# Will this change to a Trainium2 kernel pass its check?

The kernel runs 4 model parts in a row (aimv2, gmlpb, mamba370, rnnt) on the 8 cores of one Trainium2 chip. It is written with Tile and Bass and kept as a source tree under src/, which a build step joins into one file. The check builds it, runs it in the instruction-level simulator with the race detector on, and compares the outputs with a reference. The source before the change passes.

## The change

~~~diff
--- a/src/aimv2/attention.py
+++ b/src/aimv2/attention.py
@@ -1,43 +1,74 @@
-from src.aimv2.config import CHUNKS, E, PARTS, SCALE, T, TILES
+from src.aimv2.config import CHUNKS, E, SCALE, T, TILES
 from src.common.arena import BF16
 from src.common.env import ACT, ALU, AX
 from src.common.tokens import A, B0, C0
-def owner_view(mix, part, tile):
+HALF = TILES // 2
+def owner_view(mix, tile):
     t0 = 128 * tile
     n, col, t0 = (64, 0, t0) if t0 < B0 else (32, A, t0 - B0) if t0 < C0 else (64, 0, t0 - C0)
     return mix[:, t0 // n : (t0 + 128) // n, col : col + n]
-class Attention:
-    def __init__(self, env, qkv):
-        self.env, self.qkv, self.n = env, qkv, 0
-    def run(self, part, mix, banks):
-        for i in PARTS[part][1]:
-            self.block(i, owner_view(mix, part, i), *banks[self.n % len(banks)])
-            self.n += 1
-        return mix
-    def block(self, i, out, s_bank, t_bank):
-        env, nc, qkv, ident = self.env, self.env.nc, self.qkv, self.env.consts.ident
-        s = env.bank(s_bank, [128, 1536])
+class Block:
+    def __init__(self, env, qkv, mix, i, s_bank, t_banks):
+        self.env, self.qkv, self.i, self.out = env, qkv, i, owner_view(mix, i)
+        self.s_bank, self.t_banks = s_bank, t_banks
+    def scores(self):
+        env, nc, qkv = self.env, self.env.nc, self.qkv
+        self.s, st = env.bank(self.s_bank, [128, 1536]), env.tile("att_s")
+        self.top, self.bias, self.total, self.inv = (st[:, j : j + 1] for j in range(4))
         for t0, n in CHUNKS:
-            nc.tensor.matmul(s[:, t0 : t0 + n], qkv.qT[:, 128 * i : 128 * i + 128], qkv.kT[:, t0 : t0 + n], start=True, stop=True)
-        st = env.tile("att_s")
-        top, bias, total, inv = (st[:, j : j + 1] for j in range(4))
-        nc.vector.tensor_reduce(out=top, in_=s[:, :T], axis=AX.X, op=ALU.max)
-        nc.vector.tensor_scalar(out=bias, in0=top, scalar1=-SCALE, scalar2=None, op0=ALU.mult)
-        p, pt = env.tile("att_p"), env.tile("att_pt")
-        nc.scalar.activation(out=p[:], in_=s[:, :T], func=ACT.Exp, bias=bias, scale=SCALE, accum_out=total)
-        nc.vector.reciprocal(out=inv, in_=total)
-        half = TILES // 2
-        for h in range(2):
-            ps = env.bank(t_bank, [128, half, 128], BF16)
-            for j in range(half):
-                nc.tensor.transpose(out=ps[:, j, :], in_=p[:, 128 * (half * h + j) : 128 * (half * h + j + 1)], identity=ident[:])
-            (nc.scalar.copy if h == 0 else nc.vector.tensor_copy)(out=pt[:, half * h : half * h + half, :], in_=ps[:])
-        o = env.bank(s_bank + 2, [128, E])
+            nc.tensor.matmul(self.s[:, t0 : t0 + n], qkv.qT[:, 128 * self.i : 128 * self.i + 128], qkv.kT[:, t0 : t0 + n], start=True, stop=True)
+    def top_of_row(self):
+        nc = self.env.nc
+        nc.vector.tensor_reduce(out=self.top, in_=self.s[:, :T], axis=AX.X, op=ALU.max)
+        nc.vector.tensor_scalar(out=self.bias, in0=self.top, scalar1=-SCALE, scalar2=None, op0=ALU.mult)
+    def exp(self):
+        self.p, self.pt = self.env.tile("att_p"), self.env.tile("att_pt")
+        self.env.nc.scalar.activation(out=self.p[:], in_=self.s[:, :T], func=ACT.Exp, bias=self.bias, scale=SCALE, accum_out=self.total)
+    def turn(self, h):
+        nc, ps = self.env.nc, self.env.bank(self.t_banks[h], [128, HALF, 128], BF16)
+        for j in range(HALF):
+            nc.tensor.transpose(out=ps[:, j, :], in_=self.p[:, 128 * (HALF * h + j) : 128 * (HALF * h + j + 1)], identity=self.env.consts.ident[:])
+        (nc.vector.tensor_copy if h else nc.scalar.copy)(out=self.pt[:, HALF * h : HALF * h + HALF, :], in_=ps[:])
+    def values(self):
+        env, nc = self.env, self.env.nc
+        o, self.o = env.bank(self.s_bank + 2, [128, E]), env.tile("att_o")
         for j in range(TILES):
-            nc.tensor.matmul(o[:], pt[:, j, :], qkv.v[:, j, :], start=j == 0, stop=j == TILES - 1)
-        scaled = env.tile("att_o")
-        nc.vector.tensor_scalar(out=scaled[:], in0=o[:], scalar1=inv, scalar2=None, op0=ALU.mult)
-        ps = env.bank(t_bank, [128, 128], BF16)
-        nc.tensor.transpose(out=ps[:], in_=scaled[:], identity=ident[:])
-        nc.scalar.copy(out=out, in_=ps[:].rearrange("p (c n) -> p c n", c=out.shape[1]))
+            nc.tensor.matmul(o[:], self.pt[:, j, :], self.qkv.v[:, j, :], start=j == 0, stop=j == TILES - 1)
+        nc.vector.reciprocal(out=self.inv, in_=self.total)
+        nc.vector.tensor_scalar(out=self.o[:], in0=o[:], scalar1=self.inv, scalar2=None, op0=ALU.mult)
+    def emit(self):
+        ps = self.env.bank(self.t_banks[0], [128, 128], BF16)
+        self.env.nc.tensor.transpose(out=ps[:], in_=self.o[:], identity=self.env.consts.ident[:])
+        self.env.nc.scalar.copy(out=self.out, in_=ps[:].rearrange("p (c n) -> p c n", c=self.out.shape[1]))
+def pipelined(env, qkv, mix, tiles):
+    blocks = [Block(env, qkv, mix, i, 3 * (n % 2), (6, 7)) for n, i in enumerate(tiles)]
+    blocks[0].scores()
+    blocks[0].top_of_row()
+    for n, b in enumerate(blocks):
+        b.exp()
+        if n + 1 < len(blocks):
+            blocks[n + 1].scores()
+            blocks[n + 1].top_of_row()
+        if n:
+            blocks[n - 1].emit()
+        b.turn(0)
+        b.turn(1)
+        b.values()
+    blocks[-1].emit()
+def in_background(env, qkv, mix, tiles):
+    for i in tiles:
+        b = Block(env, qkv, mix, i, 4, (7, 7))
+        b.scores()
+        b.top_of_row()
+        yield
+        b.exp()
+        yield
+        b.turn(0)
+        yield
+        b.turn(1)
+        yield
+        b.values()
+        yield
+        b.emit()
+        yield
 
--- a/src/aimv2/mlp.py
+++ b/src/aimv2/mlp.py
@@ -1,13 +1,21 @@
 from src.aimv2.config import DK, GROUP, HT, LOADS
 from src.common.env import ACT, ALU
+from src.common.tables import EXP_TANH, use
 N = 96
+def silu_times(env, out, tmp, gate, up):
+    nc = env.nc
+    use(env, EXP_TANH)
+    nc.scalar.activation(out=tmp, in_=gate, func=ACT.Tanh, scale=0.5)
+    nc.vector.scalar_tensor_tensor(out=tmp, in0=tmp, scalar=1.0, in1=gate, op0=ALU.add, op1=ALU.mult)
+    nc.vector.scalar_tensor_tensor(out=out, in0=tmp, scalar=0.5, in1=up, op0=ALU.mult, op1=ALU.mult)
 class Mlp:
     def __init__(self, env):
         self.env, self.w, self.down = env, [], {}
-    def load_up(self):
+    def load_up(self, first, last):
         env = self.env
         src = [env.ins[f"aimv2_w_{n}"].rearrange("(k p) h -> p k h", p=128) for n in ("gate", "up")]
-        for i, (m0, n) in enumerate(LOADS):
+        for i in range(first, last):
+            m0, n = LOADS[i]
             w = env.tile(f"w_gu{i}")
             for j in range(2):
                 env.stream.load(w[:, j], src[j][:, :, 128 * m0 : 128 * (m0 + n)])
@@ -28,10 +36,10 @@
                     w, m = self.w[m0 + i]
                     for k in range(DK):
                         nc.tensor.matmul(ps[:, j, i, :], w[:, j, k, 128 * m : 128 * m + 128], h2[:, k, :], start=k == 0, stop=k == DK - 1)
-            act = env.tile("act_ab")
-            nc.scalar.activation(out=act[:], in_=ps[:, 0], func=ACT.Silu)
-            nc.vector.tensor_tensor(out=self.hid[:, m0 : m0 + GROUP, :], in0=act[:], in1=ps[:, 1], op=ALU.mult)
-            self.accumulate(acc, 0, range(m0, m0 + GROUP))
+            silu_times(env, self.hid[:, m0 : m0 + GROUP, :], env.tile("act_ab")[:], ps[:, 0], ps[:, 1])
+            if m0:
+                self.accumulate(acc, 0, range(m0 - GROUP, m0))
+        self.accumulate(acc, 0, range(HT - GROUP, HT))
         self.close(acc, 0)
         return self.y0T
     def accumulate(self, acc, half, tiles):
--- a/src/aimv2/mlp_tp.py
+++ b/src/aimv2/mlp_tp.py
@@ -1,7 +1,8 @@
 from concourse import bass
 from src.aimv2.config import DK, TP, TP_TILES
+from src.aimv2.mlp import silu_times
 from src.common.arena import BF16
-from src.common.env import ACT, ALU
+from src.common.env import ALU
 from src.common.exchange import exchange
 from src.common.tokens import C, CORES
 def mlp_tp(env, x2, h2):
@@ -20,8 +21,7 @@
             for k in range(DK):
                 nc.tensor.matmul(ps[j][:n], w[:, j, k, h0 : h0 + n], flat[:, :, k, :], start=k == 0, stop=k == DK - 1)
         act = env.tile("act_c")
-        nc.scalar.activation(out=act[:n], in_=ps[0][:n].rearrange("p r c -> p (r c)"), func=ACT.Silu)
-        nc.vector.tensor_tensor(out=hid[:n, m, :], in0=act[:n], in1=ps[1][:n].rearrange("p r c -> p (r c)"), op=ALU.mult)
+        silu_times(env, hid[:n, m, :], act[:n], *(p[:n].rearrange("p r c -> p (r c)") for p in ps))
     banks = env.banks([6, 7])
     for d in range(DK):
         ps = banks.tile([128, CORES, C])
--- a/src/aimv2/norm_in.py
+++ b/src/aimv2/norm_in.py
@@ -3,23 +3,30 @@
 from src.common.arena import BF16
 from src.common.env import ACT, ALU
 from src.common.norms import rsqrt
+from src.common.tables import LOG_EXP, use
 from src.common.tokens import A, B, B0, C, C0
 def norm_in(env, qkv):
     nc, x, banks = env.nc, env.ins["aimv2_x"], env.banks([0, 1])
+    tiles = [env.tile("x") for _ in range(TILES)]
     for i in range(TILES):
-        xt = env.tile("x")
-        env.stream.load(xt[:], x[128 * i : 128 * i + 128, :])
-        if i == 1:
-            qkv.load()
-        sq, rs, xn = env.tile("x_sq"), env.tile("x_rs"), env.tile("xn")
-        nc.scalar.activation(out=sq[:], in_=xt[:], func=ACT.Square, accum_out=rs[:])
+        env.stream.load(tiles[i][:], x[128 * i : 128 * i + 128, :])
+        if i in (1, 3, 5):
+            qkv.load("kvq"[i // 2])
+    use(env, LOG_EXP)
+    for i in range(0, TILES, 2):
+        sq, rs = env.tile("x_sq"), env.tile("x_rs")
+        for j in range(2):
+            nc.scalar.activation(out=sq[:], in_=tiles[i + j][:], func=ACT.Square, accum_out=rs[:, j : j + 1])
         rsqrt(env, rs[:], rs[:], 1.0 / D)
-        nc.vector.tensor_scalar(out=xn[:], in0=xt[:], scalar1=rs[:], scalar2=None, op0=ALU.mult)
-        ps = banks.tile([128, DK, 128], BF16)
-        for k in range(DK):
-            nc.tensor.transpose(out=ps[:, k, :], in_=xn[:, 128 * k : 128 * k + 128], identity=env.consts.ident[:])
-        nc.vector.tensor_copy(out=qkv.hT[:, :, 128 * i : 128 * i + 128], in_=ps[:])
-        qkv.after_tile(i)
+        xn = [env.tile("xn") for _ in range(2)]
+        for j in range(2):
+            nc.vector.tensor_scalar(out=xn[j][:], in0=tiles[i + j][:], scalar1=rs[:, j : j + 1], scalar2=None, op0=ALU.mult)
+        for j in range(2):
+            ps = banks.tile([128, DK, 128], BF16)
+            for k in range(DK):
+                nc.tensor.transpose(out=ps[:, k, :], in_=xn[j][:, 128 * k : 128 * k + 128], identity=env.consts.ident[:])
+            nc.vector.tensor_copy(out=qkv.hT[:, :, 128 * (i + j) : 128 * (i + j + 1)], in_=ps[:])
+        qkv.after_tile(i + 1)
 def own_x(env, part):
     nc, x, pid = env.nc, env.ins["aimv2_x"], env.pid
     rows = PARTS[part][0]
--- a/src/aimv2/plan.py
+++ b/src/aimv2/plan.py
@@ -3,10 +3,10 @@
 from src.common.arena import BF16, F32, Buf
 def bufs():
     b = {
-        "x": Buf([128, 1024], BF16, "a_norm", "a_norm", 4),
-        "xn": Buf([128, 1024], BF16, "a_norm", "a_norm", 3),
+        "x": Buf([128, 1024], BF16, "a_norm", "a_norm", 10),
+        "xn": Buf([128, 1024], BF16, "a_norm", "a_norm", 4),
         "x_sq": Buf([128, 1024], BF16, "a_norm", "a_norm", 2),
-        "x_rs": Buf([128, 1], F32, "a_norm", "a_norm", 4),
+        "x_rs": Buf([128, 2], F32, "a_norm", "a_norm", 4),
         "hT": Buf([128, DK, T], BF16, "a_norm", "a_att"),
         "w_qkv": Buf([128, 3, DK, E], BF16, "start", "a_att"),
         "qT": Buf([128, T], BF16, "a_qkv", "c_att"),
@@ -20,12 +20,12 @@
         "w_dn0": Buf([128, HT, 512], BF16, "a_att2", "a_mlp"),
         "w_dn1": Buf([128, HT, 512], BF16, "a_mlp", "a_rest"),
         "hid_ab": Buf([128, HT, 96], BF16, "a_mlp", "a_rest"),
-        "act_ab": Buf([128, 2, 96], BF16, "a_mlp", "a_mlp", 3),
+        "act_ab": Buf([128, 2, 96], F32, "a_mlp", "a_mlp", 3),
         "y0_ab": Buf([96, 1024], BF16, "a_rest", "g_out"),
         "w_guC": Buf([128, 2, DK, 352], BF16, "c_att", "c_up"),
         "w_dnC": Buf([128, 3, 1024], BF16, "c_att", "c_down"),
         "h2_c_all": Buf([128, DK, 512], BF16, "c_up", "c_up"),
-        "act_c": Buf([128, 512], BF16, "c_up", "c_up", 2),
+        "act_c": Buf([128, 512], F32, "c_up", "c_up", 2),
         "hid_c": Buf([128, 3, 512], BF16, "c_up", "c_down"),
         "part_c": Buf([128, 8, DK, 64], BF16, "c_down", "c_down"),
         "sums_c": Buf([128, 8, DK, 64], BF16, "c_down", "c_down"),
--- a/src/aimv2/qkv.py
+++ b/src/aimv2/qkv.py
@@ -6,18 +6,17 @@
         self.hT, self.w = env.tile("hT"), env.tile("w_qkv")
         self.qT, self.kT, self.v = (env.tile(n) for n in ("qT", "kT", "v"))
         self.banks = env.banks([2, 3, 4, 5])
-    def load(self):
-        env = self.env
-        for j, key in ((1, "k"), (2, "v"), (0, "q")):
-            env.stream.load(self.w[:, j], env.ins[f"aimv2_w_{key}"].rearrange("(k p) e -> p k e", p=128))
-            for k in range(DK):
-                env.nc.vector.tensor_scalar(out=self.w[:, j, k, :], in0=self.w[:, j, k, :], scalar1=self.vec.col("g_a", k), scalar2=None, op0=ALU.mult)
+    def load(self, key):
+        self.env.stream.load(self.w[:, "qkv".index(key)], self.env.ins[f"aimv2_w_{key}"].rearrange("(k p) e -> p k e", p=128))
+    def fold(self, j):
+        for k in range(DK):
+            self.env.nc.vector.tensor_scalar(out=self.w[:, j, k, :], in0=self.w[:, j, k, :], scalar1=self.vec.col("g_a", k), scalar2=None, op0=ALU.mult)
     def project(self, j, dst, t0, n):
         env, nc = self.env, self.env.nc
         ps = self.banks.tile([128, 512])
         for k in range(DK):
             nc.tensor.matmul(ps[:, :n], self.w[:, j, k, :], self.hT[:, k, t0 : t0 + n], start=k == 0, stop=k == DK - 1)
-        nc.scalar.copy(out=dst[:, t0 : t0 + n], in_=ps[:, :n])
+        nc.vector.tensor_copy(out=dst[:, t0 : t0 + n], in_=ps[:, :n])
     def value(self, tiles):
         nc, ps = self.env.nc, self.banks.tile([128, 4, E])
         for c, i in enumerate(tiles):
@@ -27,6 +26,9 @@
     def after_tile(self, i):
         for t0, n in CHUNKS:
             if 128 * (i + 1) == t0 + n:
+                if t0 == 0:
+                    for j in (1, 2, 0):
+                        self.fold(j)
                 self.project(1, self.kT, t0, n)
                 self.value(range(t0 // 128, (t0 + n) // 128))
                 if t0 < 768:
--- a/src/aimv2/stages.py
+++ b/src/aimv2/stages.py
@@ -1,5 +1,5 @@
-from src.aimv2.attention import Attention
-from src.aimv2.config import E
+from src.aimv2.attention import in_background, pipelined
+from src.aimv2.config import PARTS
 from src.aimv2.emit import emit
 from src.aimv2.mlp import Mlp
 from src.aimv2.mlp_tp import mlp_tp
@@ -14,31 +14,32 @@
         self.vec = Vectors(env, "aimv2", [("g_a", ins["aimv2_g_a"], 128), ("g_m", ins["aimv2_g_m"], 128)], 7)
     def critical(self):
         env = self.env
-        qkv = Qkv(env, self.vec)
+        self.qkv = qkv = Qkv(env, self.vec)
         norm_in(env, qkv)
-        self.w_o = env.tile("w_o")
-        self.mlp = Mlp(env)
-        self.mlp.load_up()
+        self.w_o, self.mlp, mix = env.tile("w_o"), Mlp(env), env.tile("mix_ab")
+        self.mlp.load_up(0, 2)
         self.xT = {p: own_x(env, p) for p in ("ab", "c")}
         env.stream.load(self.w_o[:], env.ins["aimv2_w_o"].rearrange("(k p) d -> p k d", p=128))
-        self.att = Attention(env, qkv)
-        mix = self.att.run("ab", env.tile("mix_ab"), [(0, 6), (3, 7)])
+        self.mlp.load_up(2, 6)
+        self.mlp.load_down(0)
+        pipelined(env, qkv, mix, PARTS["ab"][1])
+        got = env.tile("got_ab")
+        exchange(env, [(got[:], mix[:])], rearrange="R p S k -> S p R k")
         qkv.query_c()
-        self.mlp.load_down(0)
-        x2, h2 = self.after_attention("ab", mix, [0, 1], 2, None)
+        env.background.add(self.background())
+        env.background.step(6)
+        x2, h2 = oproj(env, "ab", self.w_o, got, self.xT["ab"], self.vec, [0, 1], 2)
         env.y0T = self.mlp.run(h2, x2)
-    def after_attention(self, part, mix, banks, rms_bank, stream):
-        env = self.env
-        got = env.tile(f"got_{part}")
-        exchange(env, [(got[:], mix[:])], stream, rearrange="R p S k -> S p R k")
-        return oproj(env, part, self.w_o, got, self.xT[part], self.vec, banks, rms_bank)
     def rest(self):
         self.mlp.load_down(1)
         y0T = self.mlp.finish()
         self.env.y0_rows = emit(self.env, "ab", y0T, 3)
     def background(self):
-        env = self.env
-        mix = self.att.run("c", env.tile("mix_c"), [(4, 7)])
-        x2, h2 = self.after_attention("c", mix, [4, 5], 6, "bg")
+        env, mix, got = self.env, self.env.tile("mix_c"), self.env.tile("got_c")
+        yield from in_background(env, self.qkv, mix, PARTS["c"][1])
+        exchange(env, [(got[:], mix[:])], "bg", rearrange="R p S k -> S p R k")
+        yield
+        x2, h2 = oproj(env, "c", self.w_o, got, self.xT["c"], self.vec, [4, 5], 6)
+        yield
         emit(env, "c", mlp_tp(env, x2, h2), 4)
 
--- /dev/null
+++ b/src/common/background.py
@@ -0,0 +1,18 @@
+class Background:
+    def __init__(self):
+        self.queue, self.done = [], 0
+    def add(self, gen):
+        self.queue.append(gen)
+    def step(self, n=1):
+        for _ in range(n):
+            while self.queue:
+                try:
+                    next(self.queue[0])
+                    self.done += 1
+                    break
+                except StopIteration:
+                    self.queue.pop(0)
+    def finish(self):
+        while self.queue:
+            self.step()
+
--- a/src/common/consts.py
+++ b/src/common/consts.py
@@ -7,14 +7,14 @@
     "ones": Buf([128, 128], BF16, "start", LAST),
     "tri": Buf([128, 512], BF16, "start", LAST),
     "causal": Buf([128, 128], F32, "start", LAST),
-    "half": Buf([128, 128], F32, "start", LAST),
+    "eps": Buf([128, 1], F32, "start", LAST),
 }
 class Consts:
     def __init__(self, env):
         nc = env.nc
         one = env.tile("one32")
-        self.half = env.tile("half")
-        nc.vector.memset(self.half[:], -0.5)
+        self.eps = env.tile("eps")
+        nc.vector.memset(self.eps[:], 1e-05)
         self.ident, self.ones, self.tri, self.causal = (env.tile(n) for n in ("ident", "ones", "tri", "causal"))
         nc.gpsimd.memset(one[:], 1.0)
         nc.gpsimd.affine_select(out=self.ident[:], in_=one[:, :128], pattern=[[-1, 128]], compare_op=ALU.is_equal, fill=0.0, base=0, channel_multiplier=1)
--- a/src/common/norms.py
+++ b/src/common/norms.py
@@ -1,10 +1,9 @@
 from src.common.env import ACT, ALU
-def log_exp_tables(env):
-    env.nc.scalar.preload_act_table_set("natural_log_exp_and_others")
+from src.common.tables import LOG_EXP, use
 def rsqrt(env, out, in_, scale):
-    nc, n = env.nc, in_.shape[-1]
-    nc.vector.tensor_scalar(out=out, in0=in_, scalar1=scale, scalar2=1e-05, op0=ALU.mult, op1=ALU.add)
-    nc.gpsimd.tensor_tensor(out=out, in0=out, in1=env.consts.half[: in_.shape[0], :n], op=ALU.pow)
+    use(env, LOG_EXP)
+    env.nc.scalar.activation(out=out, in_=in_, func=ACT.Ln, scale=scale, bias=env.consts.eps[: in_.shape[0], :])
+    env.nc.scalar.activation(out=out, in_=out, func=ACT.Exp, scale=-0.5)
 def rms_scale(env, ps, sq, rs, x, nk, size):
     nc = env.nc
     nc.scalar.activation(out=sq, in_=x, func=ACT.Square)
--- /dev/null
+++ b/src/common/tables.py
@@ -0,0 +1,7 @@
+LOG_EXP, EXP_TANH = "natural_log_exp_and_others", "exp_and_others"
+GELU, SILU, SIGMOID = "gelu_apprx_tanh_and_others", "silu_and_others", "sigmoid_and_others"
+def use(env, name):
+    if getattr(env, "act_table", None) != name:
+        env.act_table = name
+        env.nc.scalar.preload_act_table_set(name)
+
--- a/src/gmlpb/params.py
+++ b/src/gmlpb/params.py
@@ -42,7 +42,7 @@
             ps = env.bank(t % 2, [128, T], BF16)
             for s in range(TILES):
                 nc.tensor.transpose(out=ps[:, 128 * s : 128 * s + 128], in_=wp[:, s, 128 * t : 128 * t + 128], identity=env.consts.ident[:])
-            nc.any.tensor_copy(out=self.w_posT[:, t, :], in_=ps[:])
+            (nc.vector.tensor_copy if t % 2 else nc.scalar.copy)(out=self.w_posT[:, t, :], in_=ps[:])
     def outer(self):
         env = self.env
         self.w_out, self.b_out = env.tile("g_w_out"), env.tile("g_b_out")
--- a/src/gmlpb/project.py
+++ b/src/gmlpb/project.py
@@ -1,9 +1,11 @@
 from src.common.env import ACT
+from src.common.tables import GELU, use
 from src.common.tokens import A, B, B0, CORES
 from src.gmlpb.config import DK, MY, P, TILES
 def side_half(env, prm, h_all):
     nc, banks = env.nc, env.banks([0, 1, 2, 3])
     side, st = env.tile("g_side"), env.tile("g_st")
+    use(env, GELU)
     for t in range(TILES):
         ps = banks.tile([128, MY])
         for k in range(DK):
--- a/src/mamba370/conv.py
+++ b/src/mamba370/conv.py
@@ -1,7 +1,9 @@
 from src.common.env import ACT
+from src.common.tables import SILU, use
 from src.mamba370.config import T, TAPS
 def conv(env, prm, u):
     nc, banks = env.nc, env.banks([0, 1, 2, 3])
+    use(env, SILU)
     for c in (2, 3, 0, 1):
         ps = banks.tile([128, T])
         for j in range(TAPS):
--- a/src/mamba370/decay.py
+++ b/src/mamba370/decay.py
@@ -15,6 +15,6 @@
         ps = banks.tile([128, T])
         for a in range(TILES):
             nc.tensor.matmul(ps[:, 128 * a :], da[:, a, h : h + 1].to_broadcast([128, 128]), tri[:, : T - 128 * a], start=a == 0, stop=a == TILES - 1)
-        nc.any.tensor_copy(out=run_t[:, h, :], in_=ps[:])
+        (nc.vector.tensor_copy if h % 2 else nc.scalar.copy)(out=run_t[:, h, :], in_=ps[:])
     return run_t, run_r
 
--- a/src/mamba370/emit.py
+++ b/src/mamba370/emit.py
@@ -6,6 +6,6 @@
     nc, ps, y = env.nc, env.bank(0, [A, OUT // 128, 128], BF16), env.tile("y2")
     for d in range(OUT // 128):
         nc.tensor.transpose(out=ps[:, d, :], in_=y2T[:, d, :], identity=env.consts.ident[:])
-    nc.any.tensor_copy(out=y[:], in_=ps[:].rearrange("p k d -> p (k d)"))
+    nc.scalar.copy(out=y[:], in_=ps[:].rearrange("p k d -> p (k d)"))
     to_output(env, "y2", y, seq_rows(env.outs[2]))
 
--- a/src/mamba370/mix.py
+++ b/src/mamba370/mix.py
@@ -1,14 +1,16 @@
 from src.common.arena import BF16
 from src.common.env import ACT, ALU
+from src.common.tables import LOG_EXP, use
 from src.common.tokens import by_owner, seq_views
 from src.mamba370.config import E, MYH, T, TILES
 def mix_heads(env, prm, u, gate, dt, run_t, run_r):
     nc, ut = env.nc, u[:, :, 3:]
+    use(env, LOG_EXP)
     send, cb, vdt = (env.tile(f"m_{n}") for n in ("send", "cb", "vdt"))
     for b in range(TILES):
         ps, n = env.bank(2, [128, T]), T - 128 * b
         nc.tensor.matmul(ps[:, :n], ut[:, 2, 128 * b : 128 * b + 128], ut[:, 3, 128 * b :], start=True, stop=True)
-        nc.any.tensor_copy(out=cb[:, b, 128 * b :], in_=ps[:, :n])
+        (nc.vector.tensor_copy if b % 2 else nc.scalar.copy)(out=cb[:, b, 128 * b :], in_=ps[:, :n])
         ps = env.bank(3, [128, 2, 128], BF16)
         for c in range(2):
             nc.tensor.transpose(out=ps[:, c, :], in_=ut[:, c, 128 * b : 128 * b + 128], identity=env.consts.ident[:])
--- a/src/mamba370/project.py
+++ b/src/mamba370/project.py
@@ -1,4 +1,5 @@
 from src.common.env import ACT, ALU
+from src.common.tables import LOG_EXP, SILU, use
 from src.mamba370.config import COLS, DK, MYH, T, TILES
 def project(env, prm, h_all):
     nc, banks = env.nc, env.banks([0, 1, 2, 3])
@@ -16,6 +17,7 @@
         if c < 4:
             nc.vector.tensor_copy(out=u[:, c, 3:], in_=ps[:])
         else:
+            use(env, SILU)
             nc.scalar.activation(out=gate[:, c - 4, :], in_=ps[:], func=ACT.Silu)
     return u, gate, dt
 def softplus(env, out, in_, prm):
@@ -23,6 +25,7 @@
     x, e = env.tile("m_sp0"), env.tile("m_sp1")
     nc.vector.tensor_tensor(out=x[:], in0=in_, in1=prm.heads[:, 0:1, :].to_broadcast(shape), op=ALU.add)
     nc.vector.scalar_tensor_tensor(out=e[:], in0=x[:], scalar=-1.0, in1=x[:], op0=ALU.mult, op1=ALU.min)
+    use(env, LOG_EXP)
     nc.scalar.activation(out=e[:], in_=e[:], func=ACT.Exp)
     nc.scalar.activation(out=e[:], in_=e[:], func=ACT.Ln, bias=1.0)
     nc.vector.scalar_tensor_tensor(out=out, in0=x[:], scalar=0.0, in1=e[:], op0=ALU.max, op1=ALU.add)
--- a/src/rnnt/recur.py
+++ b/src/rnnt/recur.py
@@ -1,8 +1,10 @@
 from src.common.env import ACT, ALU
+from src.common.tables import SIGMOID, use
 from src.rnnt.config import DK, SEQS, STEPS
 def recur(env, prm, d):
     nc, trail = env.nc, env.tile("r_trail")
     state = env.tile("r_state")
+    use(env, SIGMOID)
     nc.vector.tensor_copy(out=state[:], in_=prm.h0T[:])
     for i in range(STEPS):
         prev = prm.h0T[:] if i == 0 else trail[:, :, i - 1, :]
--- a/src/schedule.py
+++ b/src/schedule.py
@@ -1,6 +1,8 @@
+from concourse import mybir
 from src.aimv2 import plan as aimv2_plan
 from src.aimv2.stages import Aimv2
 from src.common import consts
+from src.common.background import Background
 from src.common.env import Env
 from src.common.stream import Stream
 from src.gmlpb import plan as gmlpb_plan
@@ -9,6 +11,7 @@
 from src.mamba370.stages import Mamba
 from src.rnnt import plan as rnnt_plan
 from src.rnnt.stages import Rnnt
+E = mybir.EngineType
 STAGES = """start a_norm a_qkv a_att a_att2 a_oproj a_mlp g_w g_in a_rest m_w g_spat g_out m_in m_mix r_w m_out r_in m_emit
 r_rec r_mlp c_att c_oproj c_up c_down end""".split()
 def run(tc, ins, outs):
@@ -16,6 +19,9 @@
     with Env(tc, ins, outs, STAGES, bufs) as env:
         env.stream, env.consts = Stream(env), consts.Consts(env)
         aimv2, gmlpb, mamba, rnnt = Aimv2(env), Gmlpb(env), Mamba(env), Rnnt(env)
+        env.background = Background()
+        manual = tc.manual_schedule(engines={E.PE, E.Activation, E.DVE, E.SP})
+        manual.__enter__()
         aimv2.critical()
         gmlpb.load()
         gmlpb.enter()
@@ -31,5 +37,6 @@
         rnnt.recur()
         mamba.emit()
         rnnt.finish()
-        aimv2.background()
+        env.background.finish()
+        manual.__exit__(None, None, None)
 
~~~

## Review

The diff changes Buf entries in src/aimv2/plan.py ("x" from 4 to 10 slots, "act_ab" and "act_c" to F32) and that file imports Buf from src/common/arena.py. Which lines of src/common define Buf, place() and the banks?

~~~text
$ grep -rnE 'class |def |import ' src/common
src/common/tokens.py:5:def gathered(all_, block):
src/common/tokens.py:8:def seq_views(send):
src/common/tokens.py:10:def by_owner(nat, view):
src/common/tokens.py:14:def seq_rows(out):
src/common/arena.py:1:from dataclasses import dataclass
src/common/arena.py:2:from math import prod
src/common/arena.py:3:from concourse import mybir
src/common/arena.py:7:class Buf:
src/common/arena.py:14:    def bytes(self):
src/common/arena.py:17:def place(bufs, stages):
src/common/arena.py:31:class Arena:
src/common/arena.py:32:    def __init__(self, env, stages, bufs):
src/common/arena.py:35:    def tile(self, name, shape=None):
src/common/arena.py:40:    def bank(self, i, shape, dtype=F32):
src/common/arena.py:43:class Banks:
src/common/arena.py:44:    def __init__(self, arena, banks):
src/common/arena.py:46:    def tile(self, shape, dtype=F32):
src/common/stream.py:1:class Stream:
src/common/stream.py:2:    def __init__(self, env):
src/common/stream.py:4:    def load(self, dst, src):
src/common/consts.py:1:from src.common.arena import BF16, F32, Buf
src/common/consts.py:2:from src.common.env import ALU
src/common/consts.py:12:class Consts:
src/common/consts.py:13:    def __init__(self, env):
src/common/vectors.py:1:from src.common.arena import BF16, F32, Buf
src/common/vectors.py:2:def bufs(name, n, born, dies):
src/common/vectors.py:4:class Vectors:
src/common/vectors.py:5:    def __init__(self, env, name, parts, bank):
src/common/vectors.py:20:    def col(self, key, i=0, rows=128):
src/common/env.py:1:from contextlib import ExitStack
src/common/env.py:2:from concourse import mybir
src/common/env.py:3:from src.common.arena import Arena, Banks
src/common/env.py:5:class Env:
src/common/env.py:6:    def __init__(self, tc, ins, outs, stages, bufs):
src/common/env.py:9:    def __enter__(self):
src/common/env.py:14:    def __exit__(self, *exc):
src/common/env.py:16:    def pool(self, name):
src/common/env.py:18:    def psum_pool(self, name):
src/common/env.py:20:    def banks(self, banks):
src/common/exchange.py:1:from src.common.arena import BF16
(49 lines in all)
~~~

The grep located Buf at arena.py:7, place at line 17, Arena at line 31 and bank at line 40. How does place() choose addresses, what is its limit, and how do slots of one name and banks relate to the scheduler's tiles?

~~~text
$ cat -n src/common/arena.py | sed -n '1,50p'
1	from dataclasses import dataclass
2	from math import prod
3	from concourse import mybir
4	BF16, F32 = mybir.dt.bfloat16, mybir.dt.float32
5	LIMIT, BANK = 206 * 1024, 2048
6	@dataclass
7	class Buf:
8	    shape: list
9	    dtype: object
10	    born: str
11	    dies: str
12	    slots: int = 1
13	    @property
14	    def bytes(self):
15	        size = prod(self.shape[1:]) * (2 if self.dtype == BF16 else 4)
16	        return (size + 31) // 32 * 32 * self.slots
17	def place(bufs, stages):
18	    at, done = {}, []
19	    for name, b in sorted(bufs.items(), key=lambda kv: (-kv[1].bytes, kv[0])):
20	        lo, hi = stages.index(b.born), stages.index(b.dies)
21	        assert lo <= hi, name
22	        off = 0
23	        for o, size, l, h in sorted(done):
24	            if l <= hi and lo <= h and o < off + b.bytes and off < o + size:
25	                off = o + size
26	        at[name] = off
27	        done.append((off, b.bytes, lo, hi))
28	    top = max(o + s for o, s, _, _ in done)
29	    assert top <= LIMIT, f"SBUF plan needs {top} of {LIMIT} bytes"
30	    return at
31	class Arena:
32	    def __init__(self, env, stages, bufs):
33	        self.bufs, self.at, self.count = bufs, place(bufs, stages), {}
34	        self.sbuf, self.psum = env.pool("arena"), env.psum_pool("banks")
35	    def tile(self, name, shape=None):
36	        b, n = self.bufs[name], self.count.get(name, 0)
37	        self.count[name] = n + 1
38	        off = self.at[name] + b.bytes // b.slots * (n % b.slots)
39	        return self.sbuf.tile(list(shape or b.shape), b.dtype, offset=off, name=f"{name}_{n}")
40	    def bank(self, i, shape, dtype=F32):
41	        n = self.count[i] = self.count.get(i, 0) + 1
42	        return self.psum.tile(list(shape), dtype, offset=BANK * i, name=f"bank{i}_{n}")
43	class Banks:
44	    def __init__(self, arena, banks):
45	        self.arena, self.banks, self.n = arena, list(banks), 0
46	    def tile(self, shape, dtype=F32):
47	        self.n += 1
48	        return self.arena.bank(self.banks[(self.n - 1) % len(self.banks)], shape, dtype)
~~~

The first grep did not show the buffer list itself. The diff edits Buf entries in src/aimv2/plan.py, so that file is opened: which stages does each aimv2 buffer span, in particular "x", "qT", "mix_c", "got_c", "att_s", "att_p", "att_pt" and "att_o"?

~~~text
$ cat -n src/aimv2/plan.py | sed -n '1,60p'
1	from src.aimv2.config import DK, E, HEADS, HT, LOADS, PARTS, T, TILES
2	from src.common import vectors
3	from src.common.arena import BF16, F32, Buf
4	def bufs():
5	    b = {
6	        "x": Buf([128, 1024], BF16, "a_norm", "a_norm", 4),
7	        "xn": Buf([128, 1024], BF16, "a_norm", "a_norm", 3),
8	        "x_sq": Buf([128, 1024], BF16, "a_norm", "a_norm", 2),
9	        "x_rs": Buf([128, 1], F32, "a_norm", "a_norm", 4),
10	        "hT": Buf([128, DK, T], BF16, "a_norm", "a_att"),
11	        "w_qkv": Buf([128, 3, DK, E], BF16, "start", "a_att"),
12	        "qT": Buf([128, T], BF16, "a_qkv", "c_att"),
13	        "kT": Buf([128, T], BF16, "a_qkv", "c_att"),
14	        "v": Buf([128, TILES, E], BF16, "a_qkv", "c_att"),
15	        "att_p": Buf([128, T], BF16, "a_att", "c_att", 2),
16	        "att_pt": Buf([128, TILES, 128], BF16, "a_att", "c_att", 2),
17	        "att_s": Buf([128, 4], F32, "a_att", "c_att", 4),
18	        "att_o": Buf([128, E], BF16, "a_att", "c_att", 2),
19	        "w_o": Buf([128, HEADS, 1024], BF16, "a_norm", "c_oproj"),
20	        "w_dn0": Buf([128, HT, 512], BF16, "a_att2", "a_mlp"),
21	        "w_dn1": Buf([128, HT, 512], BF16, "a_mlp", "a_rest"),
22	        "hid_ab": Buf([128, HT, 96], BF16, "a_mlp", "a_rest"),
23	        "act_ab": Buf([128, 2, 96], BF16, "a_mlp", "a_mlp", 3),
24	        "y0_ab": Buf([96, 1024], BF16, "a_rest", "g_out"),
25	        "w_guC": Buf([128, 2, DK, 352], BF16, "c_att", "c_up"),
26	        "w_dnC": Buf([128, 3, 1024], BF16, "c_att", "c_down"),
27	        "h2_c_all": Buf([128, DK, 512], BF16, "c_up", "c_up"),
28	        "act_c": Buf([128, 512], BF16, "c_up", "c_up", 2),
29	        "hid_c": Buf([128, 3, 512], BF16, "c_up", "c_down"),
30	        "part_c": Buf([128, 8, DK, 64], BF16, "c_down", "c_down"),
31	        "sums_c": Buf([128, 8, DK, 64], BF16, "c_down", "c_down"),
32	        "y0_c": Buf([64, 1024], BF16, "c_down", "c_down"),
33	    }
34	    for i, (_, n) in enumerate(LOADS):
35	        b[f"w_gu{i}"] = Buf([128, 2, DK, 128 * n], BF16, "a_norm", "a_mlp")
36	    for part, att, o, up, end in (("ab", "a_att", "a_oproj", "a_mlp", "a_rest"), ("c", "c_att", "c_oproj", "c_up", "c_down")):
37	        n = PARTS[part][0]
38	        b |= {
39	            f"x_own_{part}": Buf([n, 1024], BF16, "a_qkv", "a_qkv"),
40	            f"xT_{part}": Buf([128, DK, n], BF16, "a_qkv", o),
41	            f"mix_{part}": Buf([128, HEADS, n], BF16, att, o),
42	            f"got_{part}": Buf([128, HEADS, n], BF16, o, o),
43	            f"x2_{part}": Buf([128, DK, n], F32, o, end),
44	            f"xg_{part}": Buf([128, DK, n], BF16, o, o),
45	            f"sq_{part}": Buf([128, DK, n], BF16, o, o),
46	            f"rs_{part}": Buf([128, n], F32, o, o),
47	            f"h2_{part}": Buf([128, DK, n], BF16, o, up),
48	            f"y0T_{part}": Buf([128, DK, n], BF16, up, end),
49	        }
50	    b["y0T_ab"].dies = "g_in"
51	    return b | vectors.bufs("aimv2", 16, "start", "c_oproj")
~~~

arena.py:17-30 packs first-fit by byte size and lets bytes be shared when stage spans do not meet. Two hazards follow: w_dn0 (born a_att2) is now loaded before query_c reads hT or w_qkv (die a_att), and mix_c and got_c (born c_att and c_oproj) are now allocated before the MLP. Which mamba370 buffers and spans compete for those bytes?

~~~text
$ grep -rnE 'Buf\(|^ +for .* in |^def bufs|STAGES =|^r_rec' src/mamba370/plan.py
4:def bufs():
5:    sp = {f"m_sp{i}": Buf([128, TILES, MYH], F32, "m_in", "m_in") for i in range(2)}
7:        "m_raw": Buf([128, 2 * DK, WIDTH], BF16, "m_w", "m_w"),
8:        "m_low": Buf([128, WIDTH], F32, "m_w", "m_w", 2),
9:        "m_w": Buf([128, DK, WIDTH], BF16, "m_w", "m_in"),
10:        "m_diag": Buf([128, 4, TAPS, 128], BF16, "m_w", "m_in"),
11:        "m_heads": Buf([128, 3, MYH], F32, "m_w", "m_mix"),
12:        "m_small": Buf([128, 3, MYH], BF16, "m_w", "m_w"),
13:        "m_skip": Buf([128, 2, 128], BF16, "m_w", "m_mix"),
14:        "m_w_o": Buf([128, INNER // 128, OUT], BF16, "m_w", "m_out"),
15:        "m_junk": Buf([64, 512], BF16, "m_in", "m_in"),
16:        "m_rs": Buf([64, 1], F32, "m_in", "m_in"),
17:        "m_h_rows": Buf([64, 512], BF16, "m_in", "m_in"),
18:        "m_h": Buf([128, DK, 64], BF16, "m_in", "m_in"),
19:        "m_y1T": Buf([128, DK, 64], BF16, "m_in", "m_in"),
20:        "m_h_all": Buf([128, DK, T], BF16, "m_in", "m_in"),
21:        "m_y1T_all": Buf([128, DK, T], BF16, "m_in", "m_out"),
22:        "m_u": Buf([128, 4, 3 + T], BF16, "m_in", "m_mix"),
23:        "m_gate": Buf([128, 2, T], BF16, "m_in", "m_mix"),
24:        "m_dt": Buf([128, TILES, MYH], F32, "m_in", "m_mix"),
25:        "m_da": Buf([128, TILES, MYH], BF16, "m_in", "m_in"),
26:        "m_run_r": Buf([128, TILES, MYH], F32, "m_in", "m_mix"),
27:        "m_run_t": Buf([128, MYH, T], F32, "m_in", "m_mix"),
28:        "m_cb": Buf([128, TILES, T], BF16, "m_mix", "m_mix"),
29:        "m_vdt": Buf([128, TILES, VAL], BF16, "m_mix", "m_mix"),
30:        "m_arg": Buf([128, T], F32, "m_mix", "m_mix", 2),
31:        "m_fade": Buf([128, T], BF16, "m_mix", "m_mix", 3),
32:        "m_send": Buf([128, 2, 8, 64], BF16, "m_mix", "m_out"),
33:        "m_got": Buf([128, 8, 2, 64], BF16, "m_out", "m_out"),
34:        "m_sq": Buf([128, 16, 64], BF16, "m_out", "m_out"),
35:        "m_rs_o": Buf([128, 64], F32, "m_out", "m_out"),
36:        "m_x": Buf([128, DK, 64], BF16, "m_in", "m_out"),
37:        "m_y": Buf([128, 64], F32, "m_out", "m_out", 2),
38:        "y2T": Buf([128, OUT // 128, 64], BF16, "m_out", "r_mlp"),
39:        "y2": Buf([64, OUT], BF16, "m_emit", "m_emit"),
~~~

The placement also needs sizes, which the plan takes from configuration constants. Which values do the constants have over src/, such as DK, E, HEADS, HT, LOADS, PARTS, T and TILES?

~~~text
$ grep -rnE '^[A-Z][A-Z_0-9]*(, [A-Z_0-9]+)* = |^[a-z, ]*CORES.* = ' src
src/aimv2/config.py:2:T, D, DK = 1280, 1024, 8
src/aimv2/config.py:3:HEADS, E = 8, 128
src/aimv2/config.py:4:HID, HT, TP = 2816, 22, 352
src/aimv2/config.py:5:SCALE = 0.088388348
src/aimv2/config.py:6:CHUNKS = [(0, 512), (512, 512), (1024, 256)]
src/aimv2/config.py:7:TILES = T // 128
src/aimv2/config.py:8:PARTS = {"ab": (A + B, range(0, 6)), "c": (C, range(6, 10))}
src/aimv2/config.py:9:TP_TILES = [(0, 128), (128, 128), (256, 96)]
src/aimv2/config.py:10:GROUP = 2
src/aimv2/config.py:11:LOADS = [(0, 4), (4, 4), (8, 4), (12, 4), (16, 4), (20, 2)]
src/aimv2/mlp.py:3:N = 96
src/schedule.py:12:STAGES = """start a_norm a_qkv a_att a_att2 a_oproj a_mlp g_w g_in a_rest m_w g_spat g_out m_in m_mix r_w m_out r_in m_emit
src/common/tokens.py:1:CORES = 8
src/common/tokens.py:2:A, B, C = 64, 32, 64
src/common/tokens.py:3:B0, C0 = CORES * A, CORES * (A + B)
src/common/tokens.py:4:SEQ = 60
src/common/arena.py:4:BF16, F32 = mybir.dt.bfloat16, mybir.dt.float32
src/common/arena.py:5:LIMIT, BANK = 206 * 1024, 2048
src/common/consts.py:3:LAST = "end"
src/common/consts.py:4:BUFS = {
src/common/env.py:4:ALU, ACT, AX = mybir.AluOpType, mybir.ActivationFunctionType, mybir.AxisListType
src/common/exchange.py:3:GROUP = [list(range(CORES))]
src/common/shards.py:1:ALL = ("core_a", "core_b", "hbm")
src/gmlpb/stages.py:9:N = A + B
src/gmlpb/config.py:1:T, D, DK = 768, 512, 4
src/gmlpb/config.py:2:HALF, MY, P = 1536, 192, 96
src/gmlpb/config.py:3:TILES = T // 128
src/gmlpb/config.py:4:EPS = 1e-05
src/gmlpb/plan.py:4:N = 96
src/gmlpb/out.py:4:N = A + B
src/mamba370/config.py:1:T, D, DK = 512, 512, 4
src/mamba370/config.py:2:HEADS, MYH, E, N = 32, 4, 64, 128
src/mamba370/config.py:3:VAL, INNER, OUT = 256, 2048, 1024
src/mamba370/config.py:4:COLS = {"val": (0, 256), "put": (256, 128), "get": (384, 128), "gate": (512, 256), "dt": (768, 4)}
src/mamba370/config.py:5:WIDTH = 772
src/mamba370/config.py:6:TILES = T // 128
src/mamba370/config.py:7:TAPS = 4
src/mamba370/config.py:8:EPS = 1e-05
src/mamba370/out.py:6:KT, DT = INNER // 128, OUT // 128
src/rnnt/config.py:1:STEPS, SEQS = 10, 6
(49 lines in all)
~~~

Besides sizes, the remaining buffers of the other models share the same arena through place(). Which Buf entries does src/ declare, with which born and dies stages?

~~~text
$ grep -rnE 'Buf\(' src
src/aimv2/plan.py:6:        "x": Buf([128, 1024], BF16, "a_norm", "a_norm", 4),
src/aimv2/plan.py:7:        "xn": Buf([128, 1024], BF16, "a_norm", "a_norm", 3),
src/aimv2/plan.py:8:        "x_sq": Buf([128, 1024], BF16, "a_norm", "a_norm", 2),
src/aimv2/plan.py:9:        "x_rs": Buf([128, 1], F32, "a_norm", "a_norm", 4),
src/aimv2/plan.py:10:        "hT": Buf([128, DK, T], BF16, "a_norm", "a_att"),
src/aimv2/plan.py:11:        "w_qkv": Buf([128, 3, DK, E], BF16, "start", "a_att"),
src/aimv2/plan.py:12:        "qT": Buf([128, T], BF16, "a_qkv", "c_att"),
src/aimv2/plan.py:13:        "kT": Buf([128, T], BF16, "a_qkv", "c_att"),
src/aimv2/plan.py:14:        "v": Buf([128, TILES, E], BF16, "a_qkv", "c_att"),
src/aimv2/plan.py:15:        "att_p": Buf([128, T], BF16, "a_att", "c_att", 2),
src/aimv2/plan.py:16:        "att_pt": Buf([128, TILES, 128], BF16, "a_att", "c_att", 2),
src/aimv2/plan.py:17:        "att_s": Buf([128, 4], F32, "a_att", "c_att", 4),
src/aimv2/plan.py:18:        "att_o": Buf([128, E], BF16, "a_att", "c_att", 2),
src/aimv2/plan.py:19:        "w_o": Buf([128, HEADS, 1024], BF16, "a_norm", "c_oproj"),
src/aimv2/plan.py:20:        "w_dn0": Buf([128, HT, 512], BF16, "a_att2", "a_mlp"),
src/aimv2/plan.py:21:        "w_dn1": Buf([128, HT, 512], BF16, "a_mlp", "a_rest"),
src/aimv2/plan.py:22:        "hid_ab": Buf([128, HT, 96], BF16, "a_mlp", "a_rest"),
src/aimv2/plan.py:23:        "act_ab": Buf([128, 2, 96], BF16, "a_mlp", "a_mlp", 3),
src/aimv2/plan.py:24:        "y0_ab": Buf([96, 1024], BF16, "a_rest", "g_out"),
src/aimv2/plan.py:25:        "w_guC": Buf([128, 2, DK, 352], BF16, "c_att", "c_up"),
src/aimv2/plan.py:26:        "w_dnC": Buf([128, 3, 1024], BF16, "c_att", "c_down"),
src/aimv2/plan.py:27:        "h2_c_all": Buf([128, DK, 512], BF16, "c_up", "c_up"),
src/aimv2/plan.py:28:        "act_c": Buf([128, 512], BF16, "c_up", "c_up", 2),
src/aimv2/plan.py:29:        "hid_c": Buf([128, 3, 512], BF16, "c_up", "c_down"),
src/aimv2/plan.py:30:        "part_c": Buf([128, 8, DK, 64], BF16, "c_down", "c_down"),
src/aimv2/plan.py:31:        "sums_c": Buf([128, 8, DK, 64], BF16, "c_down", "c_down"),
src/aimv2/plan.py:32:        "y0_c": Buf([64, 1024], BF16, "c_down", "c_down"),
src/aimv2/plan.py:35:        b[f"w_gu{i}"] = Buf([128, 2, DK, 128 * n], BF16, "a_norm", "a_mlp")
src/aimv2/plan.py:39:            f"x_own_{part}": Buf([n, 1024], BF16, "a_qkv", "a_qkv"),
src/aimv2/plan.py:40:            f"xT_{part}": Buf([128, DK, n], BF16, "a_qkv", o),
src/aimv2/plan.py:41:            f"mix_{part}": Buf([128, HEADS, n], BF16, att, o),
src/aimv2/plan.py:42:            f"got_{part}": Buf([128, HEADS, n], BF16, o, o),
src/aimv2/plan.py:43:            f"x2_{part}": Buf([128, DK, n], F32, o, end),
src/aimv2/plan.py:44:            f"xg_{part}": Buf([128, DK, n], BF16, o, o),
src/aimv2/plan.py:45:            f"sq_{part}": Buf([128, DK, n], BF16, o, o),
src/aimv2/plan.py:46:            f"rs_{part}": Buf([128, n], F32, o, o),
src/aimv2/plan.py:47:            f"h2_{part}": Buf([128, DK, n], BF16, o, up),
src/aimv2/plan.py:48:            f"y0T_{part}": Buf([128, DK, n], BF16, up, end),
src/common/consts.py:5:    "one32": Buf([128, 512], F32, "start", "start"),
src/common/consts.py:6:    "ident": Buf([128, 128], BF16, "start", LAST),
(125 lines in all)
~~~

The Buf list gives w_dn0 22528 bytes over a_att2 to a_mlp and hT 20480 bytes over a_norm to a_att, so first-fit can give them shared bytes while query_c still reads hT after load_down(0); mix_c, declared only from c_att on, may likewise share bytes with buffers of earlier stages that are still in use at its new first write. What does the library do when a tile with an explicit offset overlaps a tile that is still used later in program order?

~~~text
$ grep -rnE 'overlap|manual_schedule|offset: ?(int|Optional)|released|def release|use.after|[Dd]eadlock' docs
(library or docs, not printed)
~~~

The grep pointed to lines 48 and 62 of the Tile page: manual offsets may overlap, and a first write waits until the tiles written earlier on its bytes have had their last use. Does a write wait for every user of the overlapped tile, including readers that are issued later in program order?

~~~text
$ cat -n docs/trainium-docs/programming-models/02-tile.md | sed -n '28,82p'
(library or docs, not printed)
~~~

Line 48 of that page showed that a first write waits for the last use of every tile written earlier on its bytes; it did not describe the manual engine order. Hence mix_c, whose first write moved ahead of mlp.run, is dangerous if it lies in w_dn0. Which gmlpb Buf entries exceed w_dn0's 22528 bytes or last into c_att?

~~~text
$ grep -rnE 'Buf\(' src/gmlpb
src/gmlpb/plan.py:7:        "g_w_raw": Buf([128, DK, 2, MY], BF16, "g_w", "g_w"),
src/gmlpb/plan.py:8:        "g_w_in": Buf([128, DK, 2, MY], BF16, "g_w", "g_in"),
src/gmlpb/plan.py:9:        "g_b_a": Buf([128, DK], BF16, "g_w", "g_w"),
src/gmlpb/plan.py:10:        "g_b_row": Buf([1, MY], BF16, "g_w", "g_w"),
src/gmlpb/plan.py:11:        "g_b_u": Buf([P, 2], F32, "g_w", "g_in"),
src/gmlpb/plan.py:12:        "g_b_side": Buf([1, MY], BF16, "g_w", "g_in"),
src/gmlpb/plan.py:13:        "g_gain": Buf([128, 2, MY], BF16, "g_w", "g_spat"),
src/gmlpb/plan.py:14:        "g_b_pos": Buf([1, T], BF16, "g_w", "g_spat"),
src/gmlpb/plan.py:15:        "g_wp": Buf([128, TILES, T], BF16, "g_w", "g_w"),
src/gmlpb/plan.py:16:        "g_w_posT": Buf([128, TILES, T], BF16, "g_w", "g_spat"),
src/gmlpb/plan.py:17:        "g_w_out": Buf([P, 16, D], BF16, "g_w", "g_out"),
src/gmlpb/plan.py:18:        "g_b_out": Buf([128, D], BF16, "g_w", "g_out"),
src/gmlpb/plan.py:19:        "g_ln_c": Buf([128, DK, N], F32, "g_in", "g_in"),
src/gmlpb/plan.py:20:        "g_ln_row": Buf([128, 1, N], F32, "g_in", "g_in"),
src/gmlpb/plan.py:21:        "g_ln_sq": Buf([128, DK, N], BF16, "g_in", "g_in"),
src/gmlpb/plan.py:22:        "g_ln_rs": Buf([128, N], F32, "g_in", "g_in"),
src/gmlpb/plan.py:23:        "g_h": Buf([128, DK, N], BF16, "g_in", "g_in"),
src/gmlpb/plan.py:24:        "g_h_all": Buf([128, DK, T], BF16, "g_in", "g_in"),
src/gmlpb/plan.py:25:        "g_side": Buf([128, TILES, MY], BF16, "g_in", "g_spat"),
src/gmlpb/plan.py:26:        "g_st": Buf([128, TILES, 6], F32, "g_in", "g_in"),
src/gmlpb/plan.py:27:        "g_st_all": Buf([128, 8, TILES * 6], F32, "g_in", "g_spat"),
src/gmlpb/plan.py:28:        "g_u": Buf([P, 2, 8, N], BF16, "g_in", "g_spat"),
src/gmlpb/plan.py:29:        "g_mv": Buf([128, TILES, 2], F32, "g_spat", "g_spat"),
src/gmlpb/plan.py:30:        "g_rs": Buf([128, TILES], F32, "g_spat", "g_spat"),
src/gmlpb/plan.py:31:        "g_nrm": Buf([128, TILES, MY], BF16, "g_spat", "g_spat"),
src/gmlpb/plan.py:32:        "g_prod": Buf([P, 2, 8, N], BF16, "g_spat", "g_out"),
src/gmlpb/plan.py:33:        "g_got": Buf([P, 8, 2, N], BF16, "g_out", "g_out"),
src/gmlpb/plan.py:34:        "g_base": Buf([N, D], F32, "a_rest", "g_out"),
src/gmlpb/plan.py:35:        "y1": Buf([N, D], BF16, "g_out", "m_in"),
~~~

Which further Buf entries exist in src/rnnt, and what sizes do they give?

~~~text
$ grep -rnE 'Buf\(|^[A-Z].* = ' src/rnnt
src/rnnt/config.py:1:STEPS, SEQS = 10, 6
src/rnnt/config.py:2:T = STEPS * SEQS
src/rnnt/config.py:3:D, DK = 512, 4
src/rnnt/config.py:4:GATES, HID, HT = 12, 2048, 16
src/rnnt/config.py:5:EPS = 1e-05
src/rnnt/plan.py:7:        b[f"r_{key}"] = Buf([128, k, n], BF16, "r_w", dies)
src/rnnt/plan.py:9:        b[f"r_{key}"] = Buf([128, DK, SEQS], dt, "r_rec", "r_rec", 3)
src/rnnt/plan.py:11:        "r_h0": Buf([SEQS, D], BF16, "r_w", "r_w"),
src/rnnt/plan.py:12:        "r_h0T": Buf([128, DK, SEQS], BF16, "r_w", "r_rec"),
src/rnnt/plan.py:13:        "r_drive": Buf([128, GATES, T], F32, "r_in", "r_rec"),
src/rnnt/plan.py:14:        "r_rz": Buf([128, 2 * DK, SEQS], F32, "r_rec", "r_rec", 2),
src/rnnt/plan.py:15:        "r_trail": Buf([128, DK, STEPS, SEQS], BF16, "r_rec", "r_mlp"),
src/rnnt/plan.py:16:        "r_x": Buf([128, DK, T], F32, "r_mlp", "r_mlp"),
src/rnnt/plan.py:17:        "r_xb": Buf([128, DK, T], BF16, "r_mlp", "r_mlp"),
src/rnnt/plan.py:18:        "r_h": Buf([128, DK, T], BF16, "r_mlp", "r_mlp"),
src/rnnt/plan.py:19:        "r_hid": Buf([128, HT, T], BF16, "r_mlp", "r_mlp"),
src/rnnt/plan.py:20:        "r_ln_c": Buf([128, DK, T], F32, "r_mlp", "r_mlp"),
src/rnnt/plan.py:21:        "r_ln_row": Buf([128, 1, T], F32, "r_mlp", "r_mlp"),
src/rnnt/plan.py:22:        "r_ln_sq": Buf([128, DK, T], BF16, "r_mlp", "r_mlp"),
src/rnnt/plan.py:23:        "r_ln_rs": Buf([128, T], F32, "r_mlp", "r_mlp"),
src/rnnt/plan.py:24:        "y3T": Buf([128, DK, T], BF16, "r_mlp", "r_mlp"),
src/rnnt/plan.py:25:        "y3": Buf([T, D], BF16, "r_mlp", "r_mlp"),
~~~

The diff places load_down(0) before the background steps and Mlp.run after them. Which reads of w_dn0 come after the first write of mix_c, and do they depend on the Activation engine's later tanh?

~~~text
$ cat -n src/aimv2/mlp.py | sed -n '1,60p'
1	from src.aimv2.config import DK, GROUP, HT, LOADS
2	from src.common.env import ACT, ALU
3	N = 96
4	class Mlp:
5	    def __init__(self, env):
6	        self.env, self.w, self.down = env, [], {}
7	    def load_up(self):
8	        env = self.env
9	        src = [env.ins[f"aimv2_w_{n}"].rearrange("(k p) h -> p k h", p=128) for n in ("gate", "up")]
10	        for i, (m0, n) in enumerate(LOADS):
11	            w = env.tile(f"w_gu{i}")
12	            for j in range(2):
13	                env.stream.load(w[:, j], src[j][:, :, 128 * m0 : 128 * (m0 + n)])
14	            self.w += [(w, m) for m in range(n)]
15	    def load_down(self, half):
16	        w = self.down[half] = self.env.tile(f"w_dn{half}")
17	        src = self.env.ins["aimv2_w_down"].rearrange("(h p) d -> p h d", p=128)
18	        for h0 in range(0, HT, 11):
19	            self.env.stream.load(w[:, h0 : h0 + 11, :], src[:, h0 : h0 + 11, 512 * half : 512 * half + 512])
20	    def run(self, h2, x2):
21	        env, nc, banks = self.env, self.env.nc, self.env.banks([0, 1, 2])
22	        self.hid, self.y0T, self.x2 = env.tile("hid_ab"), env.tile("y0T_ab"), x2
23	        acc = env.bank(3, [128, 4, N])
24	        for m0 in range(0, HT, GROUP):
25	            ps = banks.tile([128, 2, GROUP, N])
26	            for j in range(2):
27	                for i in range(GROUP):
28	                    w, m = self.w[m0 + i]
29	                    for k in range(DK):
30	                        nc.tensor.matmul(ps[:, j, i, :], w[:, j, k, 128 * m : 128 * m + 128], h2[:, k, :], start=k == 0, stop=k == DK - 1)
31	            act = env.tile("act_ab")
32	            nc.scalar.activation(out=act[:], in_=ps[:, 0], func=ACT.Silu)
33	            nc.vector.tensor_tensor(out=self.hid[:, m0 : m0 + GROUP, :], in0=act[:], in1=ps[:, 1], op=ALU.mult)
34	            self.accumulate(acc, 0, range(m0, m0 + GROUP))
35	        self.close(acc, 0)
36	        return self.y0T
37	    def accumulate(self, acc, half, tiles):
38	        for m in tiles:
39	            for d in range(4):
40	                self.env.nc.tensor.matmul(acc[:, d, :], self.down[half][:, m, 128 * d : 128 * d + 128], self.hid[:, m, :], start=m == 0 and d == 0, stop=m == HT - 1 and d == 3)
41	    def close(self, acc, half):
42	        cut = slice(4 * half, 4 * half + 4)
43	        self.env.nc.vector.tensor_tensor(out=self.y0T[:, cut], in0=acc[:], in1=self.x2[:, cut], op=ALU.add)
44	    def finish(self):
45	        acc = self.env.bank(3, [128, 4, N])
46	        self.accumulate(acc, 1, range(HT))
47	        self.close(acc, 1)
48	        return self.y0T
~~~

No Buf that can meet w_dn0's span is larger, and w_dn1, of equal size, sorts after it by name, so place() puts w_dn0 at byte 0; mlp.py:40 reads it through down[0] with hid, which needs the new tanh on Activation. The copy into mix_c stands ahead of that tanh. Does manual_schedule keep each listed engine in issue order, so that this copy cannot be passed?

~~~text
$ grep -rnE manual_schedule docs/trainium-docs/programming-models
(library or docs, not printed)
~~~

Line 184 of the Tile page confirmed that a listed engine issues in written order while Tile still adds data waits. Unread, and so open: stream.load's engine, the rnnt weight spans, and the activation tables. Does the changed kernel stop in a cycle of waits?

## Verdict

1. The change fixes the order of PE, Activation, DVE and SP, loads w_dn0 before the ab attention, and runs background.step(6) before mlp.run. The six steps reach emit() of the first c block, which writes mix_c. Before, the c attention and what follows it ran in aimv2.background(), after rnnt.finish(); own_x for c and query_c already ran in critical().
2. plan.py still declares mix_c c_att to c_oproj and w_dn0 a_att2 to a_mlp, so place() (arena.py:17-30) may give them the same bytes. w_dn0, 22*512*2 = 22528 bytes, meets no larger Buf seen for its span, sorts ahead of w_dn1 of equal size, and goes to byte 0. Buffers spanning both times, such as w_o, stay above it. Among those born later, w_guC takes 11264 and w_dnC 6144, together 17408; even with x2_c (2048), got_c and h2_c (1024 each) below it, mix_c (1024) ends by 22528, inside w_dn0.
3. The Tile page says a first write waits for the last use of tiles written earlier on its bytes. The mix_c copy on Activation therefore waits for the w_dn0 matmuls of mlp.py:40.
4. Those need hid, hence silu_times' tanh on Activation, which manual order places behind that copy. The cycle closes.
5. w_dn0 also shares hT's bytes, and query_c reads hT after load_down(0). That load waits for query_c, which depends on no later load seen; likely only a delay. The engine of stream.load was not read, so this stays open.
6. Tables, the F32 act tiles and PSUM banks stay unproven; they weigh less than step 4.

Forecast: deadlock.

## The check

~~~text
tile_stack_aimv2_gmlpb_mamba370_rnnt.py: 49 modules, 1301 lines
E   concourse.bass_interp.DeadlockException: Deadlock detected!
E   Tile mix_c_0_779 (needed by I-821, InstTensorCopy from src/aimv2/attention.py:42) is waiting for a slot of tag 'offset=12288 bytes=1024 bufs=1 align_bytes=32' of pool 'arena' (bufs=1); live tiles on the bytes of that tag's free slots: w_dn0_0_514.
E   If tiles on the same bytes must be live at the same time, give one of them other bytes, for example with offset= or a larger ring window.
Core 0 deadlocked waiting for tile slot mix_c_0_779 (space=SB, bytes=131072, tag=Some("offset=12288 bytes=1024 bufs=1 align_bytes=32_arena_95")) in I-821
(cores stuck: [0]; every core's waits and its program are in check.log)
1 failed
~~~

## Finding the cause

The check showed the predicted cycle, with mix_c at byte 12288, within the bound of 22528 given in the verdict; w_dn0 covers it. Which live tiles, pool tags and waiting instructions does check.log list, and does any other tile of the c part wait too?

~~~text
$ grep -rnE 'is waiting for a slot|live tiles|I-821|w_dn0_0_514|mix_c|got_c' check.log
2:Core 0, ins I-904, InstActivation from src/common/norms.py:9 deadlocked waiting for instruction I-821, InstTensorCopy from src/aimv2/attention.py:42 to start in instruction I-904
2190:Core 0, ins I-1432, InstDMACopy from src/common/stream.py:5 deadlocked waiting for instruction I-821, InstTensorCopy from src/aimv2/attention.py:42 to start in instruction I-1432
11042:Core 0, ins I-3603, InstRemoteDMABroadcastHostgenTriggerAnt from src/common/exchange.py:7 deadlocked waiting for instruction I-821, InstTensorCopy from src/aimv2/attention.py:42 to complete in instruction I-3603
12930:Core 0, ins I-3853, BassTilePoolBoundary (release boundary of pool banks) from src/common/env.py:15 deadlocked waiting for instruction I-821, InstTensorCopy from src/aimv2/attention.py:42 to complete in instruction I-3853
15235:Core 0, ins I-3854, BassTilePoolBoundary (release boundary of pool arena) from src/common/env.py:15 deadlocked waiting for instruction I-821, InstTensorCopy from src/aimv2/attention.py:42 to complete in instruction I-3854
17304:Core 0, ins I-3988, BassTileRelease from test_sim_stack_aimv2_gmlpb_mamba370_rnnt.py::865 deadlocked waiting for instruction I-821, InstTensorCopy from src/aimv2/attention.py:42 to complete in instruction I-3988
17370:Core 0, ins I-3998, BassTileRelease from test_sim_stack_aimv2_gmlpb_mamba370_rnnt.py::865 deadlocked waiting for instruction I-821, InstTensorCopy from src/aimv2/attention.py:42 to complete in instruction I-3998
21765:Core 0 deadlocked waiting for tile slot mix_c_0_779 (space=SB, bytes=131072, tag=Some("offset=12288 bytes=1024 bufs=1 align_bytes=32_arena_95")) in instruction I-821
21876:E   Tile mix_c_0_779 (needed by I-821, InstTensorCopy from src/aimv2/attention.py:42) is waiting for a slot of tag 'offset=12288 bytes=1024 bufs=1 align_bytes=32' of pool 'arena' (bufs=1); live tiles on the bytes of that tag's free slots: w_dn0_0_514.
~~~

Every matched line names I-821, and it waits for mix_c's slot on w_dn0's bytes; got_c appears in no matched line, so those lines show no wait of it. Does lengthening the span of mix_c to cover its new first write remove the cycle?

The message names mix_c_0, needed by I-821, the Activation copy at attention.py:42 in emit(), and the live tile w_dn0_0 on its bytes. plan.py:41 declares mix_c from c_att, w_dn0 lives from a_att2 to a_mlp, and so place() let both share bytes at 12288. The change's stages.py loads w_dn0, then runs background.step(6), whose sixth step writes mix_c, and only then mlp.run. The write waits for the last w_dn0 matmul of accumulate(); that matmul needs hid, which needs the Square activation of rms_scale at norms.py:9 (I-904, of that line, waits for I-821 to start) and the tanh. Both stand behind I-821 on Activation, which manual_schedule holds in written order. The moved step, with the span left as it was, set it off.

~~~diff
--- a/src/aimv2/plan.py
+++ b/src/aimv2/plan.py
@@ -48,5 +48,6 @@
             f"y0T_{part}": Buf([128, DK, n], BF16, up, end),
         }
     b["y0T_ab"].dies = "g_in"
+    b["mix_c"].born = "a_oproj"
     return b | vectors.bufs("aimv2", 16, "start", "c_oproj")
 
~~~

The kernel likely builds and passes: mix_c gets 1024 bytes that no buffer live from a_oproj to c_oproj shares, so the copy no longer waits for w_dn0. The risk left is the SBUF limit or a further wait that this cycle hid.

~~~text
tile_stack_aimv2_gmlpb_mamba370_rnnt.py: 49 modules, 1302 lines
Relative error of output 0 in the simulator: 3.553e-03
Relative error of output 1 in the simulator: 5.389e-03
Relative error of output 2 in the simulator: 7.112e-03
Relative error of output 3 in the simulator: 8.406e-03
1 passed
~~~

## Why

The build fails with a scheduler deadlock. stages.py loads w_dn0, then runs background.step(6), whose sixth step writes mix_c (I-821, attention.py:42), and only then mlp.run, which reads w_dn0. plan.py declared mix_c from c_att, so place() put it at 12288, on w_dn0's bytes. I-821 waited for mix_c's slot while w_dn0 was live; the w_dn0 matmuls need hid, whose tanh is written behind I-821 on Activation. With only mix_c's birth moved to a_oproj, the kernel passed. The runs do not isolate the manual order from the moved step.

In these runs, mix_c deadlocked when first written before its declared span, on bytes of w_dn0 with reads still to come; it held when written after those reads, as in the old source, or with a span covering the early write.

Read before the verdict: src/common/arena.py:1-50, src/aimv2/plan.py:1-60, docs/trainium-docs/programming-models/02-tile.md:28-82, src/aimv2/mlp.py:1-60.
